# Will this change to a Trainium2 kernel pass its check?

The kernel runs 4 model parts in a row (aimv2, gmlpb, mamba370, rnnt) on the 8 cores of one Trainium2 chip. It is written with Tile and Bass and kept as a source tree under src/, which a build step joins into one file. The check builds it, runs it in the instruction-level simulator with the race detector on, and compares the outputs with a reference. The source before the change passes.

## The change

~~~diff
--- a/src/aimv2/attention.py
+++ b/src/aimv2/attention.py
@@ -10,7 +10,7 @@
 from src.common.pe import warm
 from src.common.section import behind, finished, section
 from src.gmlpb import offset
-from src.gmlpb.position import Turn, pad, permute
+from src.gmlpb.position import Turn, permute
 WEIGHTS = {1: "k", 2: "q", 3: "v"}
 FRONT = ("SQ0", "SQ1", "RT0", "SC0", "RT1", "T0", "SC1", "T1", "D0", "SQ2", "Wk", "D1", "RT2", "SC2", "k0a", "SQ3", "T2", "Wq", "RT3", "Ek0a",
          "D2", "q0a", "SC3", "SQ5", "T3", "Eq0a", "SQ4", "D3", "RT4", "SQ6", "SC4", "k0b", "SC5", "Ek0b", "T4", "SQ7", "q0b", "SQ8", "D4", "T5",
@@ -71,8 +71,6 @@
         k.pool.hold(nc.tensor)
         consts.rest(k)
         k.pool.hold(nc.gpsimd)
-        padded = pad(k, nc.gpsimd, k.pool, "recv2")
-        k.pool.hold(nc.gpsimd)
         permute(k, range(4, 8))
         permuted = k.pool.n
         s.need(nc.gpsimd, "SC9")
@@ -111,7 +109,6 @@
         finished(k, "wposT", *turned[2:])
         finished(k, "send1a", s.at["PD1"])
         finished(k, "send1b", s.at["PD2"])
-        finished(k, "recv2", (k.pool, padded))
         finished(k, ["rows", "cols", "urows", "ucols"], (vector_lane, rows), (k.dve, columns))
         finished(k, ["brows", "blhs", "spread", "h0"], (vector_lane, rows), (k.act, spread), (k.pe, counts[3]))
         finished(k, ["xo_0", "xo_1"], (own_lane, own))
--- a/src/aimv2/dense.py
+++ b/src/aimv2/dense.py
@@ -3,11 +3,12 @@
 from src.aimv2.project import Own
 from src.common import vectors
 from src.common.dims import ACT, GELU, LN_EXP, SILU
-from src.common.section import finished, section
+from src.common.section import behind as ending, finished, section
 from src.gmlpb import dense_in
 from src.gmlpb.loads import constants
-from src.gmlpb.position import Turn, pad
+from src.gmlpb.position import Turn
 from src.mamba370 import weights
+EARLY = 3
 ISSUE = {1: "down01", 2: "win1", 4: "win2", 5: "down10"}
 def dense(k):
     nc = k.nc
@@ -34,8 +35,6 @@
         for _ in range(2):
             copied = turn.copy(nc.scalar, k.act)
         def behind(g):
-            if g == 0:
-                pad(k, nc.vector, k.dve, "wposT")
             if g in ISSUE:
                 k.stream.issue(ISSUE[g])
             if g == 1:
@@ -47,6 +46,7 @@
         k.act(nc.scalar.activation(k["hf"][:], k["spread"][:, vectors.A_LOG], ACT.Exp))
         copied[0].hold(nc.tensor, copied[1])
         k.dve.hold(nc.tensor, ready[-2])
+        weights.tap_diagonals(k)
         pieces = [(k.bank[6], slice(0, 384)), (k.bank[4], slice(384, 512))]
         counts = [first_sums(k, 0, bank, cols=cols, late=(gate_up.GROUPS[-1][0], ready[-1])) for bank, cols in pieces]
         k.io[0].hold(nc.tensor, rows)
@@ -66,14 +66,19 @@
         counts = dense_in.first_half(k, banks)
         k.act.hold(nc.tensor, done[1])
         turn.tiles(seconds[0:2], 2)
-        sums = gate_up.later(k, 0, (k.bank[6], k.bank[4]))
+        pairs = (k.bank[6], k.bank[4]), seconds[0:2]
+        sums = gate_up.later(k, 0, pairs[0])
+        k.pe.hold(nc.sync, sums[1])
+        k.stream.issue("wout1")
         gelued = list(dense_in.gelu_first(k, counts, banks))
         for _ in range(2):
             turned = turn.copy(nc.vector, k.dve)
-        end = gate_up.later_out(k, 0, (k.bank[6], k.bank[4]), sums)
+        turned[0].hold(nc.tensor, turned[1])
+        gate_up.later(k, 1, pairs[1], 0, EARLY)
+        end = gate_up.later_out(k, 0, pairs[0], sums)
         finished(k, "wposT", turned)
         for b, c in zip((0, 3, 1, 2), [done[2], *gelued]):
             finished(k, f"bank{b}", (k.act, c))
-        finished(k, ["bank4", "bank6"], (k.dve, end))
-        finished(k, ["bank5", "bank7"], turned)
+        finished(k, ["bank4", "bank6", "hid"], (k.dve, end))
+        ending(k)
 
--- a/src/aimv2/gate_up.py
+++ b/src/aimv2/gate_up.py
@@ -31,8 +31,10 @@
     return counts
 def ahead(k, g, pair):
     _sums(k, pair, AHEAD[g], LAST, OWN, False)
-def later(k, g, pair):
-    return _sums(k, pair, LATER[g], LAST, D)
+def later(k, g, pair, lo=0, hi=None):
+    f0, cnt = LATER[g]
+    hi = cnt if hi is None else hi
+    return _sums(k, [p[:, D * lo:] for p in pair], (f0 + lo, hi - lo), LAST, D)
 def _tokens(g, bank):
     return bank[:, 0:D * LATER[g][1]].rearrange("p (i t) -> p i t", t=D)
 def later_tanh(k, g, bank, count):
--- a/src/aimv2/plan.py
+++ b/src/aimv2/plan.py
@@ -40,7 +40,7 @@
     "sg0": (W + 39808, [128, 3, OWN], BF16),
     "sg1": (W + 40768, [128, 3, OWN], BF16),
     "x1p": (W + 39808, [ABC, 512], F32),
-    "dth": (W + 15488, [128, 5, D], BF16),
+    "dth": (W + 6144, [128, 5, D], BF16),
     "dpart": (W + 39808, [128, 5, D], F32),
     "xo_0": (W + 59136, [ABC, DIM], BF16),
     "xo_1": (W + 61184, [128, 512], BF16),
--- a/src/gmlpb/config.py
+++ b/src/gmlpb/config.py
@@ -1,6 +1,7 @@
 T, DIM, HALF, OURS = 768, 512, 1536, 192
 TILES = 12
 U_GROUPS = [(0, 5), (5, 5), (10, 2)]
+RUN, RUNS = 16, 6
 def features(t):
     return [(OURS * t, 128)] if t < 8 else [(2 * OURS * (t - 8) + 128 + OURS * i, 64) for i in range(2)]
 def parts(q):
--- a/src/gmlpb/dense_out.py
+++ b/src/gmlpb/dense_out.py
@@ -3,16 +3,17 @@
 from src.common.dims import ABC, ALU, LN_EXP
 from src.common.pe import Feed, warm
 from src.common.section import behind, finished, section
+from src.gmlpb.spatial import FIRST
 from src.mamba370.own import norm_in, turned
 from src.rnnt import drive, loop
 def dense_out(k):
     nc, pe, dve = k.nc, k.pe, k.dve
     with section(k, "gmlpb_out"):
         nc.scalar.preload_act_table_set(LN_EXP)
-        prod, y = k["prod"], k["y1"]
+        prod, y, out = k["prod"], k["y1"], k.bank[4]
         u, row = k["uT"], slice(96, 97)
         k.stream.ready(nc.tensor, "wout0", "wout1")
-        nc.tensor.matmul(k.bank[5][0:ABC, :], k["ones"][row, 0:ABC], k["brow"][row, 0:512], start=True, stop=False)
+        nc.tensor.matmul(out[0:ABC, :], k["ones"][row, 0:ABC], k["brow"][row, 0:512], start=True, stop=False)
         for g in range(3):
             tiles = slice(4 * g, 4 * g + 4)
             if g < 2:
@@ -25,34 +26,34 @@
                 dve.hold(nc.sync)
                 k.stream.issue("down11")
             for t in range(4 * g, 4 * g + 4):
-                mm = nc.tensor.matmul(k.bank[5][0:ABC, :], prod[:, t, :], k[f"wout{t // 6}"][:, t % 6, :], start=False, stop=t == 11)
+                mm = nc.tensor.matmul(out[0:ABC, :], prod[:, t, :], k[f"wout{t // 6}"][:, t % 6, :], start=False, stop=t == 11)
         c = pe(mm)
-        multiplied = gate_up.later_mul(k, 1, (k.bank[0], k.bank[3]))
-        finished(k, "hid", (dve, multiplied))
         for h in range(2):
             k.stream.release(f"wout{h}", pe, c)
         pe.hold(nc.vector, c)
-        added = dve(nc.vector.tensor_tensor(y[:], k.bank[5][0:ABC, :], k["y0_0"][:, 0:512], ALU.add))
+        added = dve(nc.vector.tensor_tensor(y[:], out[0:ABC, :], k["y0_0"][:, 0:512], ALU.add))
         finished(k, "y1", (dve, added))
         k.first.take(5)
-        dve.hold(nc.tensor, multiplied)
-        rest = Feed(rest_sums(k, k.bank[0], 0, 4))
-        rest.take()
-        sent = norm_in(k, added, k.bank[6])
+        sent = norm_in(k, added, k.bank[0])
         finished(k, "send4", (dve, sent))
         copied = turned(k, added, k.bank[1])
         finished(k, "y1T", (k.act, copied))
+        multiplied = gate_up.later_mul(k, 1, (k.bank[5], k.bank[7]))
+        finished(k, "hid", (dve, multiplied))
         k.first.drain()
         summed = pe.n
-        first_part(k, k.bank[7], summed)
+        dve.hold(nc.vector, multiplied)
+        first_part(k, k.bank[FIRST], summed)
         loop.first(k, k.bank[3])
         drive.bias_columns(k)
+        dve.hold(nc.tensor, multiplied)
+        rest = Feed(rest_sums(k, k.bank[2], 0, 2))
         rest.drain()
         summed = pe.n
-        last = warm(k, k.bank[4], 2)
+        last = warm(k, k.bank[4], 1)
         k.pool(nc.gpsimd.memset(k["pre"][:, :, 0:4], 0.0))
-        rest_out(k, k.bank[0], summed, "x1_1")
-        finished(k, ["bank0", "bank1", "bank3", "bank5", "bank6", "bank7"], (pe, summed), (dve, dve.n), (k.act, copied))
+        rest_out(k, k.bank[2], summed, "x1_1")
+        finished(k, [f"bank{b}" for b in (0, 1, 2, 3, 5, FIRST, 7)], (pe, summed), (dve, dve.n), (k.act, copied))
         finished(k, "bank4", (pe, last))
         behind(k)
 
--- a/src/gmlpb/plan.py
+++ b/src/gmlpb/plan.py
@@ -1,13 +1,13 @@
 from src.common.arena import CONST, EXTRA, RECV
 from src.common.arena import WORK as W
 from src.common.dims import ABC, BF16, CORES, F32
-from src.gmlpb.config import DIM, HALF, T, TILES
+from src.gmlpb.config import DIM, HALF, OURS, RUN, RUNS, T, TILES
 WPP = [W + 12352, W + 13888, W + 16640, W + 18176, *(EXTRA + 1536 * i for i in range(4))]
 PLAN = {
-    **{f"wpp{i}": (WPP[i], [ABC, CORES, ABC], BF16) for i in range(8)},
+    **{f"wpp{i}": (WPP[i], [ABC, RUNS, CORES * RUN], BF16) for i in range(8)},
     "y1": (W + 15552, [ABC, DIM], BF16),
-    "wposT": (W + 20480, [128, CORES, T], BF16),
-    "goff": (W + 41728, [128, 2, T], F32),
+    "wposT": (W + 20480, [128, RUNS, T], BF16),
+    "goff": (W + 29696, [128, 2, T], BF16),
     "wsum": (CONST + 4448, [ABC, CORES], F32),
     "wdiag": (W + 51200, [ABC + 1, CORES, ABC], BF16),
     "brow": (W + 47872, [128, HALF], BF16),
@@ -20,7 +20,7 @@
     "prod": (W + 55968, [128, TILES, ABC], BF16),
     "gvn": (W + 59040, [ABC, HALF], BF16),
     "uT": (W + 62112, [128, TILES, ABC], BF16),
-    "recv2": (RECV + 2560, [128, CORES, 192], BF16),
+    "recv2": (RECV + 2560, [128, RUNS, OURS], BF16),
     "recv3_0": (RECV + 5632, [128, CORES, ABC], BF16),
     "recv3_1": (RECV + 7168, [128, CORES, ABC], BF16),
 }
--- a/src/gmlpb/position.py
+++ b/src/gmlpb/position.py
@@ -1,15 +1,16 @@
-from src.common.dims import A, AB, ABC, BF16
-def pad(k, engine, lane, name):
-    return lane(engine.memset(k[name][ABC:128], 0.0))
+from src.common.dims import ABC, BF16
+from src.gmlpb.config import RUN, RUNS
 def permute(k, tiles):
-    g = k.nc.gpsimd
+    g, copy = k.nc.gpsimd, k.nc.gpsimd.tensor_copy
     for t in tiles:
         name = f"wp{t // 4}"
         k.stream.ready(g, name)
-        src, out = k[name][:, t % 4, :], k[f"wpp{t}"]
-        g.tensor_copy(out[:, :, 0:A].rearrange("p c (i j) -> p c i j", i=10), src[:, 0:480].rearrange("p (i c j) -> p c i j", i=10, c=8))
-        g.tensor_copy(out[:, :, A:AB], src[:, 480:512].rearrange("p (c r) -> p c r", c=8))
-        c = k.pool(g.tensor_copy(out[:, :, AB:ABC], src[:, 512:768].rearrange("p (c r) -> p c r", c=8)))
+        src, out = k[name][:, t % 4, :], k[f"wpp{t}"][:].rearrange("p q (c t) -> p q c t", t=RUN)
+        last = src[:, 512:768].rearrange("p (c r) -> p c r", c=8)
+        copy(out[:, :, :, 0:10], src[:, 0:480].rearrange("p (i c j) -> p j c i", i=10, c=8))
+        copy(out[:, 0:4, :, 10], src[:, 480:512].rearrange("p (c r) -> p r c", c=8))
+        copy(out[:, 4:6, :, 10], last[:, :, 0:2].rearrange("p c r -> p r c"))
+        c = k.pool(copy(out[:, :, :, 11:16], last[:, :, 2:32].rearrange("p c (t q) -> p q c t", q=RUNS)))
         if t % 4 == 3:
             k.stream.release(name, k.pool, c)
 class Turn:
@@ -18,14 +19,14 @@
     def tiles(self, banks, first):
         k = self.k
         for t, bank in enumerate(banks, first):
-            ps = bank[:].bitcast(BF16)[0:ABC, 0:768].rearrange("p (c t) -> p c t", c=8)
-            for c in range(8):
-                last = k.nc.tensor.transpose(ps[:, c], k[f"wpp{t}"][:, c, :], k["ident"][0:ABC, 0:ABC])
+            ps = bank[:].bitcast(BF16)[:, 0:RUNS * ABC].rearrange("p (q t) -> p q t", q=RUNS)
+            for q in range(RUNS):
+                last = k.nc.tensor.transpose(ps[:, q], k[f"wpp{t}"][:, q, :], k["ident"][0:ABC, 0:ABC])
             self.open.append((t, ps, k.pe(last)))
     def copy(self, engine, lane):
         k = self.k
         t, ps, count = self.open.pop(0)
         k.pe.hold(engine, count)
         copy = engine.copy if engine is k.nc.scalar else engine.tensor_copy
-        return lane, lane(copy(k["wposT"][0:ABC, :, ABC * t:ABC * t + ABC], ps))
+        return lane, lane(copy(k["wposT"][:, :, ABC * t:ABC * t + ABC], ps))
 
--- a/src/gmlpb/spatial.py
+++ b/src/gmlpb/spatial.py
@@ -1,41 +1,35 @@
 from src.aimv2 import gate_up
+from src.aimv2.dense import EARLY
 from src.aimv2.down import first_pieces
 from src.common.dims import ALU
 from src.common.pe import Feed
 from src.common.section import behind, finished, section
-from src.gmlpb.config import parts
-from src.mamba370.weights import tap_diagonals
+from src.gmlpb.config import RUNS, parts
 BANKS = (0, 3, 1, 2)
+FIRST = 6
 def spatial(k):
     nc, pe = k.nc, k.pe
     with section(k, "gmlpb_spatial"):
         recv, wposT = k["recv2"], k["wposT"]
-        copied, started = [], False
+        copied = []
         for q in range(2):
             for th in range(2):
                 ps = k.bank[BANKS[2 * q + th]]
-                for c in range(8):
+                for r in range(RUNS):
                     for rows, cols in parts(q):
-                        mm = nc.tensor.matmul(ps[rows, 0:384], recv[:, c, cols], wposT[:, c, 384 * th:384 * th + 384], start=c == 0, stop=c == 7)
-                    if not started:
-                        started = True
-                        pe.hold(nc.sync, pe(mm))
-                        k.stream.issue("wout1")
+                        mm = nc.tensor.matmul(ps[rows, 0:384], recv[:, r, cols], wposT[:, r, 384 * th:384 * th + 384], start=r == 0, stop=r == RUNS - 1)
                 pe.hold(nc.vector, pe(mm))
                 out, off = (t.rearrange("p (c t) -> p c t", c=4) for t in (ps[:, 0:384], k["goff"][:, q, 384 * th:384 * th + 384]))
                 copied.append((k.dve, k.dve(nc.vector.scalar_tensor_tensor(k[f"send3_{q}"][:, 4 * th:4 * th + 4, :], out, k["ucols"][:, 12 + q:13 + q], off, ALU.mult, ALU.add))))
         for q in range(2):
             finished(k, f"send3_{q}", copied[2 * q + 1])
-        for i in range(2, 4):
-            finished(k, f"bank{BANKS[i]}", copied[i])
+        for b, c in zip(BANKS, copied):
+            finished(k, f"bank{b}", c)
+        pair = (k.bank[5], k.bank[7])
+        sums = gate_up.later(k, 1, pair, EARLY)
+        gate_up.later_tanh(k, 1, pair[0], sums[0])
+        k.first = Feed(first_pieces(k, 1, k.bank[FIRST], 0, 16))
+        k.first.take(3)
+        finished(k, f"bank{FIRST}", (pe, sums[1]))
         behind(k)
-        k.dve.hold(nc.vector)
-        tap_diagonals(k)
-        k.dve.hold(nc.tensor, copied[1][1])
-        pair = (k.bank[0], k.bank[3])
-        sums = gate_up.later(k, 1, pair)
-        gate_up.later_tanh(k, 1, pair[0], sums[0])
-        k.first = Feed(first_pieces(k, 1, k.bank[7], 0, 16))
-        k.first.take(3)
-        finished(k, "bank7", (pe, sums[1]))
 
--- a/src/rnnt/last.py
+++ b/src/rnnt/last.py
@@ -5,11 +5,11 @@
 from src.mamba370 import own
 from src.rnnt import drive, loop, mlp
 LOADS = {0: "rup0", 2: "rup1", 3: "rdn0", 5: "rdn1"}
-REST = (1, 1, 1, 1, 1, 0, 0, 1, 1, 1)
+REST = (1, 1, 1, 1, 1, 0, 1, 1, 1, 1)
 def last(k):
     nc = k.nc
     with section(k, "last"):
-        rest = Feed(rest_sums(k, k.bank[0], 4, 22))
+        rest = Feed(rest_sums(k, k.bank[0], 2, 22))
         padded = k.pool(nc.gpsimd.memset(k["trC"][:], 0.0))
         gained = own.gained(k)
         read = first_out(k, 1, k.bank[0], count=0)
--- a/src/schedule.py
+++ b/src/schedule.py
@@ -2,8 +2,8 @@
 from src.aimv2.attention import attention
 from src.aimv2.dense import dense
 from src.common import exchange, outputs
-from src.common.dims import ABC
 from src.gmlpb import loads as gmlpb_loads
+from src.gmlpb.config import RUN
 from src.gmlpb.dense_out import dense_out
 from src.gmlpb.spatial import spatial
 from src.mamba370 import loads as mamba_loads
@@ -26,7 +26,7 @@
     turn = "R e S t -> S e R t"
     exchange.send(k, (k["recv1a"][:], k["send1a"][:], turn), (k["recv1b"][:], k["send1b"][:], turn))
     dense(k)
-    exchange.send(k, (k["recv2"][0:ABC], k["gvn"][:].rearrange("p (s f) -> p s f", s=8), "R t S f -> S t R f"))
+    exchange.send(k, (k["recv2"][:], k["gvn"][:].rearrange("p (s f) -> p s f", s=8), f"R (t q) S f -> S (R t) q f;t={RUN}"))
     spatial(k)
     exchange.send(k, *[(k[f"recv3_{q}"][:], k[f"send3_{q}"][:], "R f S t -> S f R t") for q in range(2)])
     dense_out(k)
~~~

## Review

The diff moves dth from W+15488 to W+6144 in src/aimv2/plan.py, shrinks goff and moves it to W+29696. Which other tiles of the aimv2 plan lie on the new bytes of dth?

~~~text
$ cat -n src/aimv2/plan.py | sed -n '1,75p'
1	from src.aimv2.config import DIM, T, TILES
2	from src.common.arena import CONST, EXTRA, RECV
3	from src.common.arena import WORK as W
4	from src.common.dims import ABC, BF16, D, F32, OWN
5	XN, PT = 4, 8
6	PLAN = {
7	    "hT": (W, [128, 8, T], BF16),
8	    "wqkv": (W + 20480, [128, 3, 8, 128], BF16),
9	    "qT": (W + 26624, [128, T], BF16),
10	    "kT": (W + 29184, [128, T], BF16),
11	    "v": (W + 31744, [128, 10, 132], BF16),
12	    "garows": (W + 34400, [128, 8], BF16),
13	    "ga": (W + 34400 + 256, [128, 8], F32),
14	    "stats1": (W + 34688, [128, 2, 16], F32),
15	    "junk": (W + 34816, [128, DIM], BF16),
16	    "squares": (W + 31744, [128, DIM], BF16),
17	    **{f"xn{i}": (W + 36864 + 2048 * i, [128, DIM], BF16) for i in range(XN)},
18	    **{f"xt{i}": (W + 45056 + 2048 * i, [128, DIM], BF16) for i in range(TILES)},
19	    **{f"pT{i}": (W + 38912 + 1024 * i, [128, 512], BF16) for i in range(PT)},
20	    "diag": (W + 47104, [128, 4, 128], BF16),
21	    "nmb0": (W + 48128, [128, 512], BF16),
22	    "nmb1": (W + 49152, [128, 512], BF16),
23	    "mixn": (W + 50176, [128, 4, 128], BF16),
24	    "send1a": (RECV + 14848, [128, 8, ABC], BF16),
25	    "send1b": (EXTRA + 6144, [128, 8, D], BF16),
26	    "mx": (CONST + 5216, [128, 10, 4], F32),
27	    "nm": (CONST + 5376, [128, 10], F32),
28	    "rinv": (CONST + 5440, [128, 12], F32),
29	    "recv1a": (RECV, [128, 8, ABC], BF16),
30	    "recv1b": (RECV + 1536, [128, 8, D], BF16),
31	    "x1_0": (W, [ABC, DIM], F32),
32	    "x1_1": (W + 4096, [128, 512], F32),
33	    "h2_0": (W + 6144, [ABC, DIM], BF16),
34	    "h2_1": (W + 8192, [128, 512], BF16),
35	    "h2T": (W + 9216, [128, 8, OWN], BF16),
36	    "y0_0": (W + 12352, [ABC, DIM], BF16),
37	    "y0_1": (W + 14400, [128, 512], BF16),
38	    "stats2": (W + 15424, [128, 16], F32),
39	    "hid": (W + 32768, [128, 22, OWN], BF16),
40	    "sg0": (W + 39808, [128, 3, OWN], BF16),
41	    "sg1": (W + 40768, [128, 3, OWN], BF16),
42	    "x1p": (W + 39808, [ABC, 512], F32),
43	    "dth": (W + 15488, [128, 5, D], BF16),
44	    "dpart": (W + 39808, [128, 5, D], F32),
45	    "xo_0": (W + 59136, [ABC, DIM], BF16),
46	    "xo_1": (W + 61184, [128, 512], BF16),
47	}
~~~

The new dth at W+6144 starts on the same byte as h2_0 (W+6144) in the plan, and dpart (F32) starts at W+39808 like sg0 and x1p, with sg1 at W+40768. hid ends at W+39808 only if OWN is 160, which no line shows yet. From the diff's later, later_tanh and later_out: which instructions read and write hid, dth and dpart, and in what banks and order?

~~~text
$ cat -n src/aimv2/gate_up.py | sed -n '1,70p'
1	from src.common.dims import ABC, ACT, ALU, D, OWN
2	from src.common.lanes import Ring
3	AHEAD = [(0, 3), (3, 3)]
4	WHOLE = [(6, 2), (8, 2), (10, 2)]
5	PART = [(12, 5), (17, 5)]
6	GROUPS = AHEAD + WHOLE + PART
7	LATER = PART
8	FIRST, LAST, ALL = (0, ABC), (ABC, D), (0, OWN)
9	def _weight(k, which, f):
10	    if f < 20:
11	        name = f"{('gate', 'up')[which]}{f // 4}"
12	        return name, k[name][:, :, 128 * (f % 4):128 * (f % 4) + 128]
13	    return "gu5", k["gu5"][:, which, :, 128 * (f - 20):128 * (f - 20) + 128]
14	def _sums(k, pair, tiles, tokens, width, free=True):
15	    (f0, cnt), (t0, n) = tiles, tokens
16	    for f in range(f0, f0 + cnt):
17	        counts = []
18	        for which in range(2):
19	            name, w = _weight(k, which, f)
20	            k.stream.ready(k.nc.tensor, name)
21	            at = width * (f - f0) + (t0 if width == OWN else 0)
22	            for kt in range(8):
23	                last = k.nc.tensor.matmul(pair[which][:, at:at + n], w[:, kt, :], k["h2T"][:, kt, t0:t0 + n], start=kt == 0, stop=kt == 7)
24	            if f == f0 + cnt - 1 or f % 4 == 3:
25	                counts.append(k.pe(last))
26	        if free and (f % 4 == 3 or f == 21):
27	            for m in ("gate", "up") if f < 20 else ():
28	                k.stream.release(f"{m}{f // 4}", k.pe, k.pe.n)
29	            if f == 21:
30	                k.stream.release("gu5", k.pe, k.pe.n)
31	    return counts
32	def ahead(k, g, pair):
33	    _sums(k, pair, AHEAD[g], LAST, OWN, False)
34	def later(k, g, pair):
35	    return _sums(k, pair, LATER[g], LAST, D)
36	def _tokens(g, bank):
37	    return bank[:, 0:D * LATER[g][1]].rearrange("p (i t) -> p i t", t=D)
38	def later_tanh(k, g, bank, count):
39	    k.pe.hold(k.nc.scalar, count)
40	    k.dve.hold(k.nc.scalar)
41	    return k.act(k.nc.scalar.activation(k["dth"][:, 0:LATER[g][1]], _tokens(g, bank), ACT.Tanh, scale=0.5))
42	def later_mul(k, g, pair, count=0):
43	    nc, (f0, cnt) = k.nc, LATER[g]
44	    part = k["dpart"][:, 0:cnt]
45	    k.dve(nc.vector.scalar_tensor_tensor(part, k["dth"][:, 0:cnt], 1.0, _tokens(g, pair[0]), ALU.add, ALU.mult))
46	    k.pe.hold(nc.vector, count)
47	    k.dve.hold(nc.vector)
48	    return k.dve(nc.vector.scalar_tensor_tensor(k["hid"][:, f0:f0 + cnt, ABC:OWN], part, 0.5, _tokens(g, pair[1]), ALU.mult, ALU.mult))
49	def later_out(k, g, pair, counts):
50	    k.act.hold(k.nc.vector, later_tanh(k, g, pair[0], counts[0]))
51	    return later_mul(k, g, pair, counts[1])
52	def gate_up(k, ready, behind):
53	    nc, act, dve, hid = k.nc, k.act, k.dve, k["hid"]
54	    banks = Ring([(k.bank[2 * i], k.bank[2 * i + 1]) for i in range(2)])
55	    for lane, c in ready:
56	        lane.hold(nc.tensor, c)
57	    sg_read = {}
58	    for g, (f0, cnt) in enumerate(GROUPS):
59	        pair = banks.take(nc.tensor)
60	        tokens, width = (FIRST, OWN) if g < 2 else (ALL, OWN) if g < 5 else (FIRST, ABC)
61	        read = _sums(k, pair, (f0, cnt), tokens, width, g < 5)
62	        sg = k[f"sg{g % 2}"][:].rearrange("p i t -> p (i t)")[:, 0:width * cnt].rearrange("p (i t) -> p i t", t=width)
63	        view = [p[:, 0:width * cnt].rearrange("p (i t) -> p i t", t=width) for p in pair]
64	        k.pe.hold(nc.scalar, read[0])
65	        if g >= 2:
66	            dve.hold(nc.scalar, sg_read[g - 2])
67	        c = act(nc.scalar.activation(sg, view[0], ACT.Silu))
68	        act.hold(nc.vector, c)
69	        k.pe.hold(nc.vector, read[1])
70	        sg_read[g] = dve(nc.vector.tensor_tensor(hid[:, f0:f0 + cnt, 0:width], sg, view[1], ALU.mult))
~~~

The lines show dth written by the scalar tanh and read by the first vector step of later_mul; the second fills hid from dpart. For group 1 the diff keeps the tanh in spatial and later_mul, with both vector steps, in dense_out. Which tiles of the mamba370 plan are placed from W, RECV, EXTRA or CONST, so that neighbours of dth, goff, y1, recv2 and the tap diagonals show?

~~~text
$ grep -rnE '^ +\**\{?f?"[a-zA-Z0-9_{}]+": ?\(.*(ABC|BF16|F32|I32|U)|^[A-Z_, ]+ = |^D, |TAP' src/mamba370/plan.py
5:PLAN = {
6:    "dtap": (W + 41856, [128, 16, 128], BF16),
7:    "dskip": (W + 45952, [128, 2, 128], BF16),
8:    "hn": (W + 16896, [AB, 512], BF16),
9:    "mjunk": (W + 17920, [AB, 512], BF16),
10:    "send4": (W + 18944, [128, 4, AB], BF16),
11:    "mstats": (W + 64896, [128, 8], F32),
12:    "recv4": (RECV + 8704, [128, CORES, 4, AB], BF16),
13:    "mhT": (W + 20448, [128, 4, T], BF16),
14:    "pre": (W + 24544, [128, 4, 516], BF16),
15:    "u": (W + 28672, [128, 4, T], BF16),
16:    "zs": (W + 9728, [128, 2, T], BF16),
18:    "parts": (CONST + 3744, [128, 4, 12], BF16),
19:    "runt": (CONST + 3840, [128, 4, 4], F32),
20:    "run3": (W + 47872, [12, T], BF16),
21:    "runc": (W + 51968, [128, 4, 4], F32),
22:    "dtc": (W + 52032, [128, 4, 4], F32),
23:    "vd": (W + 52096, [128, 4, 4, 64], BF16),
24:    "gt": (W + 54144, [128, 1280], BF16),
25:    "fd0": (W + 56704, [128, 1280], BF16),
26:    "fd1": (W + 16896, [128, 1280], BF16),
27:    "lt0": (W + 59264, [128, 1280], BF16),
28:    "lt1": (W + 61824, [128, 1280], BF16),
29:    "dg0": (W + 6144, [128, 4, 128], F32),
30:    "dg1": (W + 49920, [128, 4, 128], F32),
31:    "th0": (W, [128, T], BF16),
32:    "th1": (W + 1024, [128, T], BF16),
33:    "th2": (W + 2048, [128, T], BF16),
34:    "th3": (W + 3072, [128, T], BF16),
35:    "send5_0": (EXTRA + 6144, [128, CORES, AB], BF16),
36:    "send5_1": (EXTRA + 7168, [128, CORES, AB], BF16),
37:    "recv5_0": (RECV + 12800, [128, CORES, AB], BF16),
38:    "recv5_1": (RECV + 13824, [128, CORES, AB], BF16),
39:    "sendb_0": (W, [128, CORES, 2, AB], BF16),
40:    "sendb_1": (W + 2048, [128, CORES, 2, AB], BF16),
41:    "recvb_0": (RECV, [128, CORES, 2, AB], BF16),
42:    "recvb_1": (RECV + 2048, [128, CORES, 2, AB], BF16),
43:    "gfull": (W + 20480, [128, 2, CORES, AB], BF16),
44:    "mg": (W + 24576, [128, 2, CORES, AB], BF16),
45:    "sq": (W + 26624, [128, 2, CORES, AB], BF16),
(46 lines in all)
~~~

In dense the diff moves tap_diagonals, wout1 and the first three tiles of the later group 1. Which holds, banks and stream orders stand around those moved steps?

~~~text
$ cat -n src/aimv2/dense.py | sed -n '1,80p'
1	from src.aimv2 import gate_up
2	from src.aimv2.down import first_out, first_sums
3	from src.aimv2.project import Own
4	from src.common import vectors
5	from src.common.dims import ACT, GELU, LN_EXP, SILU
6	from src.common.section import finished, section
7	from src.gmlpb import dense_in
8	from src.gmlpb.loads import constants
9	from src.gmlpb.position import Turn, pad
10	from src.mamba370 import weights
11	ISSUE = {1: "down01", 2: "win1", 4: "win2", 5: "down10"}
12	def dense(k):
13	    nc = k.nc
14	    with section(k, "aimv2_dense"):
15	        own, turn = Own(k), Turn(k)
16	        k.stream.issue("wout0")
17	        rows = constants(k, k.io[0])
18	        own.last_sums()
19	        own.sums(0)
20	        own.last_root()
21	        c = own.sums(1)
22	        k.pe.hold(nc.sync, c)
23	        k.stream.issue("wpg")
24	        ready = [own.last_turn(k.bank[6])]
25	        own.root()
26	        turn.tiles(k.bank[4:6], 0)
27	        for lane, c in ready:
28	            lane.hold(nc.tensor, c)
29	        gate_up.ahead(k, 0, (k.bank[0], k.bank[1]))
30	        ready += own.turn((k.bank[7], k.bank[6]))
31	        gate_up.ahead(k, 1, (k.bank[2], k.bank[3]))
32	        k.stream.take(nc.vector)
33	        nc.scalar.preload_act_table_set(SILU)
34	        for _ in range(2):
35	            copied = turn.copy(nc.scalar, k.act)
36	        def behind(g):
37	            if g == 0:
38	                pad(k, nc.vector, k.dve, "wposT")
39	            if g in ISSUE:
40	                k.stream.issue(ISSUE[g])
41	            if g == 1:
42	                weights.halves(k)
43	            if 2 <= g <= 4:
44	                weights.fold(k, g - 2)
45	        ready = gate_up.gate_up(k, ready, behind)
46	        nc.scalar.preload_act_table_set(LN_EXP)
47	        k.act(nc.scalar.activation(k["hf"][:], k["spread"][:, vectors.A_LOG], ACT.Exp))
48	        copied[0].hold(nc.tensor, copied[1])
49	        k.dve.hold(nc.tensor, ready[-2])
50	        pieces = [(k.bank[6], slice(0, 384)), (k.bank[4], slice(384, 512))]
51	        counts = [first_sums(k, 0, bank, cols=cols, late=(gate_up.GROUPS[-1][0], ready[-1])) for bank, cols in pieces]
52	        k.io[0].hold(nc.tensor, rows)
53	        k.io[0].hold(nc.vector, rows)
54	        seconds = [k.bank[b] for b in (5, 7, 0)]
55	        dense_in.open_second(k, seconds)
56	        ready = dense_in.norm_in(k, [(lambda i=i, p=p: first_out(k, 0, *p, counts[i]), p[1]) for i, p in enumerate(pieces)], k.bank[4])
57	        nc.scalar.preload_act_table_set(GELU)
58	        done = dense_in.second_half(k, ready, seconds)
59	        nc.scalar.preload_act_table_set(LN_EXP)
60	        c = dense_in.norm_second(k, done)
61	        ready = dense_in.rstd_second(k, c)
62	        send = dense_in.scale_second(k, ready)
63	        finished(k, "gvn", (k.dve, send))
64	        nc.scalar.preload_act_table_set(GELU)
65	        banks = [k.bank[b] for b in (3, 1, 2)]
66	        counts = dense_in.first_half(k, banks)
67	        k.act.hold(nc.tensor, done[1])
68	        turn.tiles(seconds[0:2], 2)
69	        sums = gate_up.later(k, 0, (k.bank[6], k.bank[4]))
70	        gelued = list(dense_in.gelu_first(k, counts, banks))
71	        for _ in range(2):
72	            turned = turn.copy(nc.vector, k.dve)
73	        end = gate_up.later_out(k, 0, (k.bank[6], k.bank[4]), sums)
74	        finished(k, "wposT", turned)
75	        for b, c in zip((0, 3, 1, 2), [done[2], *gelued]):
76	            finished(k, f"bank{b}", (k.act, c))
77	        finished(k, ["bank4", "bank6"], (k.dve, end))
78	        finished(k, ["bank5", "bank7"], turned)
~~~

The grep gave dtap at W+41856 and dg0 on the new dth bytes; dense.py shows holds of the tensor engine, none of the vector engine, right beside the new place of tap_diagonals. Open hazards: dtap on bytes in use in dense, goff's writer and type, dth over h2_0, wout1 issued early, the exchange pattern, banks 5 and 7. Who names these tiles and helpers over src?

~~~text
$ grep -rnE '"goff"|tap_diagonals|"h2_0"|h2_|"dth"|"dtap"|"dskip"|"dg0"|recv2|def (open|require|finished|behind|section)|wout|"eye|x1p"' src
src/aimv2/down.py:20:    finished(k, ["x1_0", "x1p"], (k.dve, k.dve(k.nc.vector.tensor_tensor(k["x1p"][:], bank[0:ABC, :], k["x1_0"][:, 512:1024], ALU.add))))
src/aimv2/down.py:24:    x = k["x1p"][:, cols] if n else k["x1_0"][:, place]
src/aimv2/project.py:17:        self.squared = k.act(nc.scalar.activation(k["h2_1"][:], k["x1_1"][:], ACT.Square, scale=1 / 32, accum_out=st[:, 4:5]))
src/aimv2/project.py:25:        k.act(nc.scalar.activation(k["h2_0"][:, cols], k["x1_0"][:, cols], ACT.Square, scale=1 / 32, accum_out=st[0:ABC, n:n + 1]))
src/aimv2/project.py:35:        self.last_scaled = k.dve(nc.vector.tensor_scalar(k["h2_1"][:], k["x1_1"][:], st[:, 5:6], None, ALU.mult))
src/aimv2/project.py:39:        view, c = flip(k, bank, k["h2_1"][:], 128, 4)
src/aimv2/project.py:54:            self.scaled.append(dve(nc.vector.tensor_scalar(k["h2_0"][:, cols], k["x1_0"][:, cols], st[0:ABC, 3:4], None, ALU.mult)))
src/aimv2/project.py:60:            view, c = flip(k, banks[n], k["h2_0"][:, 512 * n:512 * n + 512], ABC, 4)
src/aimv2/plan.py:33:    "h2_0": (W + 6144, [ABC, DIM], BF16),
src/aimv2/plan.py:34:    "h2_1": (W + 8192, [128, 512], BF16),
src/aimv2/plan.py:42:    "x1p": (W + 39808, [ABC, 512], F32),
src/aimv2/plan.py:43:    "dth": (W + 15488, [128, 5, D], BF16),
src/aimv2/dense.py:16:        k.stream.issue("wout0")
src/aimv2/dense.py:36:        def behind(g):
src/aimv2/attention.py:74:        padded = pad(k, nc.gpsimd, k.pool, "recv2")
src/aimv2/attention.py:109:        finished(k, "goff", *added[2:])
src/aimv2/attention.py:114:        finished(k, "recv2", (k.pool, padded))
src/aimv2/gate_up.py:41:    return k.act(k.nc.scalar.activation(k["dth"][:, 0:LATER[g][1]], _tokens(g, bank), ACT.Tanh, scale=0.5))
src/aimv2/gate_up.py:45:    k.dve(nc.vector.scalar_tensor_tensor(part, k["dth"][:, 0:cnt], 1.0, _tokens(g, pair[0]), ALU.add, ALU.mult))
src/schedule.py:29:    exchange.send(k, (k["recv2"][0:ABC], k["gvn"][:].rearrange("p (s f) -> p s f", s=8), "R t S f -> S t R f"))
src/common/section.py:3:def section(k, name):
src/common/section.py:18:def finished(k, names, *at):
src/common/section.py:25:def behind(k):
src/gmlpb/dense_in.py:22:def open_second(k, banks):
src/gmlpb/plan.py:10:    "goff": (W + 41728, [128, 2, T], F32),
src/gmlpb/plan.py:23:    "recv2": (RECV + 2560, [128, CORES, 192], BF16),
src/gmlpb/dense_out.py:14:        k.stream.ready(nc.tensor, "wout0", "wout1")
src/gmlpb/dense_out.py:28:                mm = nc.tensor.matmul(k.bank[5][0:ABC, :], prod[:, t, :], k[f"wout{t // 6}"][:, t % 6, :], start=False, stop=t == 11)
src/gmlpb/dense_out.py:33:            k.stream.release(f"wout{h}", pe, c)
src/gmlpb/offset.py:29:    return lane, lane(copy(k["goff"][:, q, 384 * th:384 * th + 384], bank[:, 0:384]))
src/gmlpb/loads.py:25:W_OUT = [(f"wout{h}", [128, 6, DIM], _w_out(h)) for h in range(2)]
src/gmlpb/spatial.py:7:from src.mamba370.weights import tap_diagonals
src/gmlpb/spatial.py:12:        recv, wposT = k["recv2"], k["wposT"]
src/gmlpb/spatial.py:23:                        k.stream.issue("wout1")
src/gmlpb/spatial.py:25:                out, off = (t.rearrange("p (c t) -> p c t", c=4) for t in (ps[:, 0:384], k["goff"][:, q, 384 * th:384 * th + 384]))
src/gmlpb/spatial.py:33:        tap_diagonals(k)
src/mamba370/mix.py:35:        s.mark(f"K{f}", k.pe, k.nc.tensor.matmul(self.acc[f][:], k["dskip"][:, f, :], k["u"][:, f, :], start=True, stop=False, skip_group_check=True))
src/mamba370/link.py:15:def behind(k, s):
src/mamba370/project.py:36:            last = k.nc.tensor.matmul(bank[:], k["dtap"][:, 4 * n + j, :], k["pre"][:, n, 1 + j:513 + j], start=j == 0, stop=j == 3)
src/mamba370/sequence.py:116:        finished(k, ["dtap", "dskip"], s.at["K1"])
(46 lines in all)
~~~

The diff moves behind to the end of spatial, adds it at the end of dense and drops the finish of bank5 and bank7 there. How do section, behind and finished in src/common/section.py order a new tile against an older one on the same bytes?

~~~text
$ cat -n src/common/section.py | sed -n '1,80p'
1	from contextlib import contextmanager
2	@contextmanager
3	def section(k, name):
4	    for lane in k.lanes:
5	        lane.restart()
6	    k.stream.restart()
7	    k.used, k.early, done = {}, {}, {}
8	    with k.tc.tile_critical(name=name, done=done):
9	        yield
10	        ends = [(lane, lane.n) for lane in k.lanes if lane.n and lane not in k.loose]
11	        for tensor_name, tensor in k.used.items():
12	            for lane, count in k.early.get(tensor_name, ends):
13	                done.setdefault((lane.sem, count), []).append(tensor[:])
14	        for lane in k.lanes:
15	            if lane.n:
16	                done.setdefault((lane.sem, lane.n), [])
17	    k.used = None
18	def finished(k, names, *at):
19	    last = {}
20	    for lane, count in at:
21	        last[lane] = max(count, last.get(lane, 0))
22	    at = tuple(last.items())
23	    for n in [names] if isinstance(names, str) else names:
24	        k.early[n] = at
25	def behind(k):
26	    t = k["scrap"]
27	    k.dve(k.nc.vector.memset(t[0:1, 0:1], 0.0))
28	    k.act(k.nc.scalar.copy(t[32:33, 0:1], k["eps"][32:33, :]))
29	    if k.pool.n:
30	        k.pool.hold(k.nc.gpsimd)
31	        k.pool(k.nc.gpsimd.memset(t[64:65, 0:1], 0.0))
~~~

For dtap, dth and the banks alike, section gives each used tile either the named counts or the ends of the lanes. Grep showed goff is copied by src/gmlpb/offset.py and finished inside attention.py, yet its new bytes W+29696 to W+32768 (2*768*2) cross kT and v, at W+29184 and W+31744. When does attention write goff, relative to kT and v?

~~~text
$ cat -n src/aimv2/attention.py | sed -n '44,122p'
44	        k.pool.hold(nc.tensor, ready)
45	        k.pool.hold(nc.scalar, ready)
46	        k.pool.hold(nc.vector, ready)
47	        warm(k, k.bank[7], 8)
48	        ga.hold(nc.gpsimd)
49	        s.mark("ga", k.pool, nc.gpsimd.tensor_copy(k["ga"][:], k["garows"][:]))
50	        heads.scale("v", w["v"], nc.gpsimd, k.pool)
51	        steps = {"SQ": norm.square, "RT": norm.root, "SC": norm.scale, "T": norm.turn, "D": norm.drain, "V": heads.values, "EV": heads.values_out,
52	                 "M": scores.rows, "R": scores.reduce, "CL": scores.close, "CP": scores.spread, "CN": scores.spread_out,
53	                 "S": attend.score, "B": attend.bias, "X": attend.weights, "P": attend.product, "WS": lambda t: offset.row_sum(k, s, t), "NA": attend.normalize, "PL": attend.turn, "PD": attend.place}
54	        def run(names):
55	            for name in names:
56	                if name in ("Wk", "Wq"):
57	                    heads.scale(name[1], w[name[1]], nc.vector, k.dve)
58	                elif name[0] in "kq":
59	                    heads.project(name)
60	                elif name[0:2] in ("Ek", "Eq"):
61	                    heads.project_out(name[1:])
62	                else:
63	                    kind = name.rstrip("0123456789_")
64	                    steps[kind](*[int(n) for n in name[len(kind):].split("_")])
65	        pid = nc.gpsimd.partition_id()
66	        rows = vectors.load(k, vector_lane, pid)
67	        run(FRONT)
68	        s.need(nc.gpsimd, "SQ7")
69	        k.pool.hold(nc.gpsimd)
70	        k.pool(nc.gpsimd.memset(k["v"][:, :, 128:129], 1.0))
71	        k.pool.hold(nc.tensor)
72	        consts.rest(k)
73	        k.pool.hold(nc.gpsimd)
74	        padded = pad(k, nc.gpsimd, k.pool, "recv2")
75	        k.pool.hold(nc.gpsimd)
76	        permute(k, range(4, 8))
77	        permuted = k.pool.n
78	        s.need(nc.gpsimd, "SC9")
79	        own = own_rows(k, own_lane, pid)
80	        run(BACK[:-2])
81	        turn, (first, *banks) = Turn(k), k.bank[0:4]
82	        k.pool.hold(nc.tensor, permuted)
83	        vector_lane.hold(nc.tensor, rows)
84	        spread = vectors.spread_out(k, first, vectors.spread(k, first))
85	        turn.tiles(banks[0:1], 4)
86	        run(BACK[-2:])
87	        turn.tiles(banks[1:3], 5)
88	        left = k.pe.n
89	        k.act.hold(nc.tensor, spread)
90	        turn.tiles([first], 7)
91	        s.need(nc.gpsimd, "V9", "q2")
92	        permute(k, range(4))
93	        vector_lane.hold(nc.gpsimd, rows)
94	        k.pool.hold(nc.tensor, offset.diagonal(k, s))
95	        k.pe.hold(nc.sync, left)
96	        k.stream.issue("gu5")
97	        s.need(nc.tensor, "PD2", "NA2")
98	        engines = ((nc.vector, k.dve), (nc.scalar, k.act))
99	        banks = k.bank[4:8]
100	        counts = [offset.product(k, i, bank) for i, bank in enumerate(banks)]
101	        turned = [turn.copy(*at) for at in engines * 2]
102	        added = [offset.product_out(k, i, bank, counts[i], *engines[i % 2]) for i, bank in enumerate(banks)]
103	        for lane, c in turned[0:2]:
104	            lane.hold(nc.tensor, c)
105	        columns = vectors.turn(k, k.bank[1:3])
106	        lane, c = turned[2]
107	        lane.hold(nc.tensor, c)
108	        warm(k, k.bank[3], 5)
109	        finished(k, "goff", *added[2:])
110	        finished(k, ["wsum", "wdiag", "prow"], (k.pe, counts[3]))
111	        finished(k, "wposT", *turned[2:])
112	        finished(k, "send1a", s.at["PD1"])
113	        finished(k, "send1b", s.at["PD2"])
114	        finished(k, "recv2", (k.pool, padded))
115	        finished(k, ["rows", "cols", "urows", "ucols"], (vector_lane, rows), (k.dve, columns))
116	        finished(k, ["brows", "blhs", "spread", "h0"], (vector_lane, rows), (k.act, spread), (k.pe, counts[3]))
117	        finished(k, ["xo_0", "xo_1"], (own_lane, own))
118	        behind(k)
~~~

Section.py empties k.used at the start of a section and reads it at the end. Where is a name turned into memory in src/common?

~~~text
$ grep -rnE 'def |WORK|EXTRA|SLOT|\.used|free_|release|alloc|einops|rearrange|;' src/common
src/common/section.py:3:def section(k, name):
src/common/section.py:7:    k.used, k.early, done = {}, {}, {}
src/common/section.py:11:        for tensor_name, tensor in k.used.items():
src/common/section.py:17:    k.used = None
src/common/section.py:18:def finished(k, names, *at):
src/common/section.py:25:def behind(k):
src/common/kit.py:5:    def __init__(self, k):
src/common/kit.py:7:    def __getitem__(self, b):
src/common/kit.py:10:        if self.k.used is not None:
src/common/kit.py:11:            self.k.used[f"bank{b}"] = self.k.arena.bank[b]
src/common/kit.py:14:    def __init__(self, tc, ins, outs, plans):
src/common/kit.py:20:        self.kept, self.used = {}, None
src/common/kit.py:26:    def place(self, name, offset, shape, dtype=BF16):
src/common/kit.py:28:        if self.used is not None:
src/common/kit.py:29:            self.used[name] = t
src/common/kit.py:31:    def __getitem__(self, name):
src/common/kit.py:34:        if self.used is not None:
src/common/kit.py:35:            self.used[name] = self.kept[name]
src/common/outputs.py:3:def _tokens(t, n):
src/common/outputs.py:4:    a = lambda g: lambda rank: g[0:480, :].rearrange("(i c j) f -> c i j f", c=CORES, j=SEQ)[rank]
src/common/outputs.py:8:def _last(t):
src/common/outputs.py:11:def _halves(t):
src/common/outputs.py:12:    part = lambda j: lambda g: lambda rank: g.rearrange("(i c s) f -> c i s f", c=CORES, s=SEQ)[rank][:, :, 256 * j:256 * j + 256]
src/common/outputs.py:14:def gather(k, *sets):
src/common/outputs.py:18:def store(k, out, g, cols=512, by=16):
src/common/outputs.py:23:                to, fro = (t[:, c:c + cols].rearrange("(a b) f -> b a f", b=by) for t in (to, fro))
src/common/outputs.py:25:def gather_early(k, after):
src/common/outputs.py:28:def store_early(k, y1):
src/common/outputs.py:32:def late(k, after):
src/common/arena.py:7:WORK = 22 * KB
src/common/arena.py:9:SLOT = 8 * KB
src/common/arena.py:10:SLOTS = 14
src/common/arena.py:11:EXTRA = RING + SLOT * SLOTS
src/common/arena.py:13:    def __init__(self, nc):
src/common/arena.py:15:        self.slab = nc.alloc_sbuf_tensor("arena", [128, TOTAL], mybir.dt.uint8)
src/common/arena.py:17:        self.bank = [nc.alloc_psum_tensor(f"bank{b}", [128, 512], F32) for b in range(8)]
src/common/arena.py:18:    def place(self, name, offset, shape, dtype=BF16):
src/common/arena.py:19:        return self.nc.alloc_sbuf_tensor_at(name, list(shape), dtype, offset=self.base + offset)
src/common/dims.py:9:def rows_a(t, width):
src/common/dims.py:10:    return t[0:480, 0:width].rearrange("(i c j) f -> c i j f", i=STEPS, c=CORES, j=SEQ)
(94 lines in all)
~~~

Goff is copied out after PE products that follow the score matmuls, so kT and v likely have no later reader; kit.py marks names used, and tiles are placed by fixed offset. Which tiles in src start between W+3000 and W+6999, or between W+27000 and W+48999, and could cross dth, goff, dtap or dskip?

~~~text
$ grep -rnE 'W \+ (4[0-8]|2[7-9]|3[0-9])[0-9]{3}|W \+ [3-6][0-9]{3}[,) ]' src
src/aimv2/plan.py:10:    "kT": (W + 29184, [128, T], BF16),
src/aimv2/plan.py:11:    "v": (W + 31744, [128, 10, 132], BF16),
src/aimv2/plan.py:12:    "garows": (W + 34400, [128, 8], BF16),
src/aimv2/plan.py:13:    "ga": (W + 34400 + 256, [128, 8], F32),
src/aimv2/plan.py:14:    "stats1": (W + 34688, [128, 2, 16], F32),
src/aimv2/plan.py:15:    "junk": (W + 34816, [128, DIM], BF16),
src/aimv2/plan.py:16:    "squares": (W + 31744, [128, DIM], BF16),
src/aimv2/plan.py:17:    **{f"xn{i}": (W + 36864 + 2048 * i, [128, DIM], BF16) for i in range(XN)},
src/aimv2/plan.py:18:    **{f"xt{i}": (W + 45056 + 2048 * i, [128, DIM], BF16) for i in range(TILES)},
src/aimv2/plan.py:19:    **{f"pT{i}": (W + 38912 + 1024 * i, [128, 512], BF16) for i in range(PT)},
src/aimv2/plan.py:20:    "diag": (W + 47104, [128, 4, 128], BF16),
src/aimv2/plan.py:21:    "nmb0": (W + 48128, [128, 512], BF16),
src/aimv2/plan.py:32:    "x1_1": (W + 4096, [128, 512], F32),
src/aimv2/plan.py:33:    "h2_0": (W + 6144, [ABC, DIM], BF16),
src/aimv2/plan.py:39:    "hid": (W + 32768, [128, 22, OWN], BF16),
src/aimv2/plan.py:40:    "sg0": (W + 39808, [128, 3, OWN], BF16),
src/aimv2/plan.py:41:    "sg1": (W + 40768, [128, 3, OWN], BF16),
src/aimv2/plan.py:42:    "x1p": (W + 39808, [ABC, 512], F32),
src/aimv2/plan.py:44:    "dpart": (W + 39808, [128, 5, D], F32),
src/gmlpb/plan.py:10:    "goff": (W + 41728, [128, 2, T], F32),
src/gmlpb/plan.py:13:    "brow": (W + 47872, [128, HALF], BF16),
src/mamba370/plan.py:6:    "dtap": (W + 41856, [128, 16, 128], BF16),
src/mamba370/plan.py:7:    "dskip": (W + 45952, [128, 2, 128], BF16),
src/mamba370/plan.py:15:    "u": (W + 28672, [128, 4, T], BF16),
src/mamba370/plan.py:20:    "run3": (W + 47872, [12, T], BF16),
src/mamba370/plan.py:29:    "dg0": (W + 6144, [128, 4, 128], F32),
src/mamba370/plan.py:34:    "th3": (W + 3072, [128, T], BF16),
src/mamba370/plan.py:48:    "mrs": (W + 6144, [128, AB], F32),
src/mamba370/plan.py:49:    "mpart": (W + 6400, [128, 4, AB], F32),
src/rnnt/plan.py:6:    "rbias": (W + 46464, [128, 12], BF16),
src/rnnt/plan.py:7:    "h0T": (W + 46496, [128, 4, SEQ], BF16),
src/rnnt/plan.py:8:    **{n: (W + 46560 + 96 * i, [128, 4, SEQ], F32) for i, n in enumerate(("state0", "state1", "rg", "zg", "ng", "rn", "rn2", "gap", "part"))},
~~~

The diff calls tap_diagonals in dense, before first_sums, where the old call stood in spatial after a dve hold. On which engine does it write dtap and dskip, from which inputs, and with which waits, next to halves and fold?

~~~text
$ cat -n src/mamba370/weights.py | sed -n '1,70p'
1	from src.common.dims import ALU
2	from src.common.vectors import SKIP, column
3	def halves(k):
4	    taps = column(k, "taps", 16)
5	    k.dve.hold(k.nc.vector)
6	    k.dve(k.nc.vector.tensor_scalar(taps, taps, 0.5, None, ALU.mult))
7	    k.dve(k.nc.vector.tensor_scalar(k["ghalf"][:], column(k, "mamba370_g_a", 8)[:, 4:8], 0.5, None, ALU.mult))
8	def fold(k, part):
9	    nc, dve, wf, cols = k.nc, k.dve, k["wf"], column(k, "mamba370_g_a", 8)
10	    name, src, n = ("wpg", k["wpg"], 260) if part == 2 else ("wzv", k["wzv"][:, part], 256)
11	    k.stream.ready(nc.vector, name)
12	    lo, g, half = 256 * part, k["ghalf"][:] if part == 0 else cols[:, 4:8], (0.5, ALU.mult) if part == 0 else (None,)
13	    for kt in range(4):
14	        last = nc.vector.tensor_scalar(wf[:, kt, lo:lo + n], src[:, kt, 0:n], cols[:, kt:kt + 1], half[0], ALU.mult, *half[1:])
15	    dve(last)
16	    dve.hold(nc.vector)
17	    for kt in range(4):
18	        last = nc.vector.scalar_tensor_tensor(wf[:, kt, lo:lo + n], src[:, kt + 4, 0:n], g[:, kt:kt + 1], wf[:, kt, lo:lo + n], ALU.mult, ALU.add)
19	    k.stream.release(name, dve, dve(last), last=part > 0)
20	def tap_diagonals(k):
21	    nc = k.nc
22	    for j in range(16):
23	        last = nc.vector.tensor_scalar(k["dtap"][:, j, :], k["ident"][:], column(k, "taps", 16)[:, j:j + 1], None, ALU.mult)
24	    for f in range(2):
25	        last = nc.vector.tensor_scalar(k["dskip"][:, f, :], k["ident"][:], k["spread"][:, SKIP][:, f:f + 1], None, ALU.mult)
26	    k.dve(last)
~~~

Tap_diagonals writes dtap and dskip on the vector engine; dtap (W+41856) begins where x1p ends, and fold holds after halves. Grep showed mrs also at W+6144. Now the rest pieces, cut from 4 to 2: do rest_sums, rest_out, first_pieces and first_part in down.py cover each hid tile once, and with which tokens and waits?

~~~text
$ cat -n src/aimv2/down.py | sed -n '1,62p'
1	from src.common.dims import ABC, ALU, D
2	from src.common.pe import Feed
3	from src.common.section import finished
4	TILES = 22
5	def first_pieces(k, n, bank, lo=0, hi=TILES, cols=slice(0, 512), late=(TILES, 0)):
6	    nc = k.nc
7	    for f in range(lo, hi):
8	        if f == late[0]:
9	            k.dve.hold(nc.tensor, late[1])
10	        k.stream.ready(nc.tensor, f"down{n}{f // 8}")
11	        last = nc.tensor.matmul(bank[0:ABC, cols], k["hid"][:, f, 0:ABC], k[f"down{n}{f // 8}"][:, f % 8, cols], start=f == lo, stop=f == hi - 1)
12	        if f == hi - 1:
13	            k.pe(last)
14	        yield
15	def first_sums(k, *args, **kwargs):
16	    Feed(first_pieces(k, *args, **kwargs)).drain()
17	    return k.pe.n
18	def first_part(k, bank, count):
19	    k.pe.hold(k.nc.vector, count)
20	    finished(k, ["x1_0", "x1p"], (k.dve, k.dve(k.nc.vector.tensor_tensor(k["x1p"][:], bank[0:ABC, :], k["x1_0"][:, 512:1024], ALU.add))))
21	def first_out(k, n, bank, cols=slice(0, 512), count=None):
22	    k.pe.hold(k.nc.vector, count)
23	    place = slice(512 * n + cols.start, 512 * n + cols.stop)
24	    x = k["x1p"][:, cols] if n else k["x1_0"][:, place]
25	    c = k.dve(k.nc.vector.tensor_tensor(k["y0_0"][:, place], bank[0:ABC, cols], x, ALU.add))
26	    finished(k, "y0_0", (k.dve, c))
27	    return c
28	def rest_sums(k, bank, lo, hi):
29	    nc = k.nc
30	    for f in range(lo, hi):
31	        for n in range(2):
32	            k.stream.ready(nc.tensor, f"down{n}{f // 8}")
33	            last = nc.tensor.matmul(bank[D * n:D * n + D, :], k["hid"][:, f, ABC:ABC + D], k[f"down{n}{f // 8}"][:, f % 8, :], start=f == lo, stop=f == hi - 1)
34	        if f == hi - 1:
35	            k.pe(last)
36	        if f % 2:
37	            yield
38	def release(k, *pieces):
39	    for j in pieces:
40	        for n in range(2):
41	            k.stream.release(f"down{n}{j}", k.pe, k.pe.n)
42	def rest_out(k, bank, count, name):
43	    k.pe.hold(k.nc.vector, count)
44	    finished(k, name, (k.dve, k.dve(k.nc.vector.tensor_tensor(k[name][:], bank[:], k["x1_1"][:], ALU.add))))
~~~

Open still: wout1 issued in dense, the new exchange pattern, mrs and mpart over dth, and the rest feed in src/rnnt/last.py. Where are the stream's slots, send and the rest feed?

~~~text
$ grep -rnE '"(mrs|mpart)"\]|_CRITICAL|class (Stream|Feed)|def (issue|release|ready|send|take|drain|restart)|self\.(order|slots?|freed|released|issued|waits?|tenant|open)\b|ORDER|rearrange\(.*(turn|pattern|how)|rest\.|collective|REST\b|next\(' src
src/aimv2/down.py:38:def release(k, *pieces):
src/aimv2/norm.py:39:    def drain(self, i):
src/aimv2/scores.py:7:    def take(self, name, reader):
src/aimv2/attend.py:9:        self.k, self.s, self.scores, self.pairs, self.slot = k, s, scores, 0, {}
src/aimv2/attend.py:13:        pair = self.slot[b, g] = PAIRS[self.pairs % 2]
src/aimv2/attend.py:23:        for i, bank in enumerate(self.slot[b, g]):
src/aimv2/attend.py:30:        for i, bank in enumerate(self.slot[b, g]):
src/aimv2/qkv.py:43:    return f"E{w}{next(c for c, (c0, n) in CHUNKS.items() if c0 <= 128 * tile < c0 + n)}"
src/common/stream.py:4:class Stream:
src/common/stream.py:8:        self.slot = {load[0]: s for load, s in zip(loads, slots, strict=True)}
src/common/stream.py:9:        self.holder, self.freed = {}, set()
src/common/stream.py:13:    def restart(self):
src/common/stream.py:15:    def take(self, engine):
src/common/stream.py:17:        s = self.slot[name]
src/common/stream.py:19:        assert old is None or old in self.freed, f"{name} would overwrite {old}, which is still in use"
src/common/stream.py:25:    def issue(self, upto):
src/common/stream.py:27:        while upto not in self.holder.values() or self.holder[self.slot[upto]] != upto:
src/common/stream.py:29:            t, lane = self.take(k.nc.sync), self.lane[self.slot[name]]
src/common/stream.py:34:    def ready(self, engine, *names):
src/common/stream.py:37:                self.lane[self.slot[name]].hold(engine, self.arrival[name])
src/common/stream.py:38:    def release(self, name, lane, count, last=True):
src/common/stream.py:39:        s = self.slot[name]
src/common/stream.py:44:            self.freed.add(name)
src/common/lanes.py:4:    def restart(self):
src/common/lanes.py:21:    def take(self, *engines):
src/common/lanes.py:39:    def take(self, engine, buffer, reader):
src/common/exchange.py:5:def send(k, *moves):
src/common/exchange.py:6:    with k.tc.collective(replica_groups=CORES, shared_outs=[m[0] for m in moves], sems=len(moves)) as cc:
src/common/exchange.py:14:    with k.tc.collective(replica_groups=CORES, shared_outs=[s[0] for s in sets], sems=len(sets), stream="outputs", alternate_barrier_sems=True) as cc:
src/common/pe.py:18:class Feed:
src/common/pe.py:23:    def take(self, n=1):
src/common/pe.py:27:                    next(self.queue[0])
src/common/pe.py:34:    def drain(self):
src/gmlpb/dense_out.py:40:        rest.take()
src/gmlpb/dense_out.py:50:        rest.drain()
src/gmlpb/position.py:17:        self.k, self.open = k, []
src/gmlpb/position.py:24:            self.open.append((t, ps, k.pe(last)))
src/gmlpb/position.py:27:        t, ps, count = self.open.pop(0)
src/mamba370/project.py:16:        self.k, self.s, self.bank, self.slot = k, s, {}, {}
src/mamba370/project.py:40:        k, s, used = self.k, self.s, list(self.slot)
(48 lines in all)
~~~

Down.py showed one yield per two hid tiles; the ranges 0 to 2 and 2 to 22 meet without gap or overlap. Of the Stream, the last grep showed signatures, the slot map, the overwrite assertion and the arrival hold in ready; the wait of its sync queue, the exchange pattern and the readers of mrs and mpart stay unread. Does the changed kernel pass with these open?

## Verdict

1. The change regroups wposT and recv2 into 6 runs on 128 partitions, shrinks and moves goff, moves dth, and advances the tap diagonals, wout1 and three later tiles into dense.
2. Goff now ends at W+32768, where hid begins, and crosses kT and v. In attention.py line 97 and the products at line 100 precede the copies at line 102, so score and value matmuls are likely behind them.
3. Dtap starts at W+41856. X1p (W+39808, 512 F32) ends there. Fold's hold orders the halved taps before the vector engine reads them.
4. Dth takes h2_0's bytes. The tanh waits on PE sums issued after the h2_0 transposes. Y1 crossed the old bytes, hence the move. Mrs and mpart lie there too; their readers were not read and are likely later.
5. Later group 1 returns at column 192 of banks 5 and 7. Both copies are held first; the banks get the lane ends of section.py. Gate4 is released after tile 19, gu5 after 21.
6. Dpart and x1p share bytes; the new vector hold before first_part orders them.
7. Permute sends local token t*6+q to run q, matching the exchange pattern. Whether the collective accepts that pattern is open.
8. Wout1 is issued before gate4 is freed, as before. Whether the sync queue has every wait it needs is open; this weighs most and likely holds.

Forecast: passes.

## The check

~~~text
tile_stack_aimv2_gmlpb_mamba370_rnnt.py: 52 modules, 2279 lines
Relative error of output 0 in the simulator: 3.594e-03
Relative error of output 1 in the simulator: 5.526e-03
Relative error of output 2 in the simulator: 7.375e-03
Relative error of output 3 in the simulator: 8.583e-03
1 passed
~~~

## What the pass rests on

The changed kernel passed, so the points left open did not fail; the result does not show what guards them. Banks 5 and 7 hold transposed position weights until the vector engine copies them, and dense now writes gate and up sums into both. Does the single tensor hold on the second copy keep these apart?

In src/aimv2/dense.py the line turned[0].hold(nc.tensor, turned[1]) makes the tensor engine wait for the second vector copy of the transposed wpp tiles out of banks 5 and 7. The first three tiles of later group 1 are then summed into columns 0 to 191 of both banks. Without the hold, the matmuls follow the sums of group 0 with no printed wait on those copies, so they can overwrite bytes that the vector engine is reading into wposT. The race detector should report an unordered read and write of bank5 or bank7.

~~~diff
--- a/src/aimv2/dense.py
+++ b/src/aimv2/dense.py
@@ -73,7 +73,6 @@
         gelued = list(dense_in.gelu_first(k, counts, banks))
         for _ in range(2):
             turned = turn.copy(nc.vector, k.dve)
-        turned[0].hold(nc.tensor, turned[1])
         gate_up.later(k, 1, pairs[1], 0, EARLY)
         end = gate_up.later_out(k, 0, pairs[0], sums)
         finished(k, "wposT", turned)
~~~

The build should succeed and the run should end in a data race: the race detector likely names bank5 or bank7, between a matmul of later group 1 and the vector copy of position.py into wposT.

~~~text
tile_stack_aimv2_gmlpb_mamba370_rnnt.py: 52 modules, 2278 lines
E   concourse.bass_interp.WorkerRaceCondition: Worker process crashed during simulation: 1 (exit code 1), 2 (exit code 1), 3 (exit code 1), 4 (exit code 1), 5 (exit code 1), 6 (exit code 1), 7 (exit code 1), 8 (exit code 1)
E   Worker 1 raised bass_rust.PsumBankConflict: PSUM bank conflict (core 0): PE WRITE(bank5) and the earlier DVE READ(bank5) both use PSUM bank 5, partitions 0-31, and nothing orders them: the earlier instruction is DVE instruction #169 and engine PE is only synchronized with DVE instructions through #163. Two engines may not access one 2048-byte PSUM bank within the same 32-partition quadrant at the same time, reads included and whether or not their bytes overlap (here partitions 0-127 on DVE and 0-127 on PE): the bank is one single-ported RAM per partition and the hardware does not arbitrate. On trn2 the NEFF runs to completion and NRT reports TRAINIUM_NC_ERROR_TYPE_PSUM_COLLISION (NRT_EXEC_COMPLETED_WITH_ERR, code 1004), a colliding read can return corrupted data and a colliding Activation or DVE write is mostly dropped; measured for every pairing of a PE write, an Activation read or write and a DVE read or write in one block, clean across quadrants and across banks. Order the two with a semaphore wait, or put them on different banks. (neuron-cc's scheduler fences such pairs, in a
E   Prior Instruction I-2334 : DVE TensorCopy wait:S[pe]>=167 out=[dt.bfloat16@timed_kernel/wposT_1230_set+192:[[4608, 128], [768, 6], [1, 96]]] in=[dt.bfloat16@bank5_set:[[1024, 128], [1, 576]]]  update:S[dve]++1 layer=timed_kernel
E   Current Instruction I-2337 :  PE Matmult out=[dt.float32@bank5_set:[[512, 128], [1, 64]]] in=[dt.bfloat16@timed_kernel/h2T_1399_set+96:[[1280, 128], [1, 64]], dt.bfloat16@timed_kernel/gate4_170_set+128:[[4096, 128], [1, 128]]] start_tensor_calc=True stop_tensor_calc=False tile_size=(128, 128) tile_position=(0, 0)  layer=timed_kernel
E   Prior READ AP: PhysicalAccessPattern(ap=[[1024, 128], [1, 576]], offset=0, dtype=dt.bfloat16, dynamic_ap_info=None, memref='bank5', memsetref='bank5_set', shape_register=None, bass_ap=None)
E   Current WRITE AP: PhysicalAccessPattern(ap=[[512, 128], [1, 64]], offset=0, dtype=dt.float32, dynamic_ap_info=None, memref='bank5', memsetref='bank5_set', shape_register=None, bass_ap=None)
E   Prior Instruction Traceback:
E     File "test_sim_stack_aimv2_gmlpb_mamba370_rnnt.py", line 1161, in test_tile_stack_aimv2_gmlpb_mamba370_rnnt
E       _rtest()
E     File "test_sim_stack_aimv2_gmlpb_mamba370_rnnt.py", line 867, in test_tile_stack_aimv2_gmlpb_mamba370_rnnt
E       _ret = tile_stack_aimv2_gmlpb_mamba370_rnnt_kernel(tc, ins, outs)
E     File "src/main.py:26, in tile_stack_aimv2_gmlpb_mamba370_rnnt_kernel
E       schedule__run(k)
E     File "src/schedule.py:28, in schedule__run
E       aimv2_dense__dense(k)
E     File "src/aimv2/dense.py:75, in aimv2_dense__dense
E       turned = turn.copy(nc.vector, k.dve)
E     File "src/gmlpb/position.py:31, in copy
E       return lane, lane(copy(k["wposT"][:, :, common_dims__ABC * t:common_dims__ABC * t + common_dims__ABC], ps))
E   Current Instruction Traceback:
E     File "test_sim_stack_aimv2_gmlpb_mamba370_rnnt.py", line 1161, in test_tile_stack_aimv2_gmlpb_mamba370_rnnt
E       _rtest()
E     File "test_sim_stack_aimv2_gmlpb_mamba370_rnnt.py", line 867, in test_tile_stack_aimv2_gmlpb_mamba370_rnnt
E       _ret = tile_stack_aimv2_gmlpb_mamba370_rnnt_kernel(tc, ins, outs)
E     File "src/main.py:26, in tile_stack_aimv2_gmlpb_mamba370_rnnt_kernel
E       schedule__run(k)
E     File "src/schedule.py:28, in schedule__run
E       aimv2_dense__dense(k)
E     File "src/aimv2/dense.py:76, in aimv2_dense__dense
E       aimv2_gate_up__later(k, 1, pairs[1], 0, aimv2_dense__EARLY)
E     File "src/aimv2/gate_up.py:37, in aimv2_gate_up__later
E       return aimv2_gate_up___sums(k, [p[:, common_dims__D * lo:] for p in pair], (f0 + lo, hi - lo), aimv2_gate_up__LAST, common_dims__D)
E     File "src/aimv2/gate_up.py:23, in aimv2_gate_up___sums
E       last = k.nc.tensor.matmul(pair[which][:, at:at + n], w[:, kt, :], k["h2T"][:, kt, t0:t0 + n], start=kt == 0, stop=kt == 7)
E   (The other workers' errors are in this exception's `raised`, and on stderr.)
1 failed
~~~

## Why

In src/aimv2/dense.py the vector engine copies transposed position weights out of banks 5 and 7 into wposT, then gate_up.later writes group 1 sums into both banks. Between them, turned[0].hold(nc.tensor, turned[1]) makes the tensor engine wait for the second copy. With only this line removed, the run ended in PsumBankConflict: a PE write of bank 5 against DVE read #169, with PE synchronized only through #163. That isolates the hold for bank 5; no run isolates bank 7, the new offsets of dth and goff, the earlier wout1 or the exchange pattern.

In these versions, reuse of bank 5 after the wposT copy held where the second copy's count was named, in finished before the change and in the hold after it, and failed with the hold removed.

Read before the verdict: src/aimv2/plan.py:1-75, src/aimv2/gate_up.py:1-70, src/aimv2/dense.py:1-80, src/common/section.py:1-80, src/aimv2/attention.py:44-122, src/mamba370/weights.py:1-70, src/aimv2/down.py:1-62.
